# Will this change to a Trainium2 kernel pass its check?

The kernel runs 3 model parts in a row (pe, gru, lumina) on the 8 cores of one Trainium2 chip. It is written with Tile and Bass and kept as a source tree under src/, which a build step joins into one file. The check builds it, runs it in the instruction-level simulator with the race detector on, and compares the outputs with a reference. The source before the change passes.

## The change

~~~diff
--- a/src/gru/layer.py
+++ b/src/gru/layer.py
@@ -1,6 +1,7 @@
 from src.common import tables
 from src.common.lines import Batch
-from src.gru import load, output, steps
+from src.gru import load, output, state, steps
+from src.gru.config import KC
 def prefetch(k):
     up = k.up_done
     for items, mark in ((load.input_weights(k), up[0]), (load.recurrent_weights(k), up[3]), (load.output_weights(k), up[5])):
@@ -12,9 +13,18 @@
         k.pool.after(line, mark)
     load.small(k, batch)
     return batch
-def run(k, y, small, between=()):
-    sb = k.sb
-    g = steps.run(k, y, small, between)
+class Entry:
+    def __init__(self, k, small):
+        self.k, self.g, self.small, self.spread = k, steps.Steps(), small, None
+    def chunk(self, c, mark):
+        if c == 0:
+            steps.first_state(self.k, self.g, self.small)
+        if c < KC:
+            self.spread = state.spread_input(self.k, c, mark)
+        self.last = mark
+def run(k, entry, between=()):
+    sb, g = k.sb, entry.g
+    steps.run(k, g, entry.spread, entry.last, between)
     tables.use(k, tables.ATTENTION)
     late = output.rows(k, g, 4, 2, 0, [(k.dve, g.mul_n[5])], sb.g_y1[:, 1])
     return g, late, lambda: output.rows(k, g, 0, 4, 2, [(k.act, g.sig_z[5])], sb.g_y1[:, 0])
--- a/src/gru/state.py
+++ b/src/gru/state.py
@@ -1,14 +1,12 @@
 from src.common.names import P
 from src.gru.config import EACH, FIRST_BLOCK, KC, SEQ, STEPS
 BANK_A, BANK_B = 5, 6
-def spread_input(k, y):
-    nc, sb = k.nc, k.sb
-    k.dve.after(k.dve, y[KC - 1])
-    for c in range(KC):
-        src = sb.pe_y0[:, c, SEQ * FIRST_BLOCK : SEQ * (FIRST_BLOCK + STEPS)].rearrange("p (s b) -> p s b", b=SEQ)
-        dst = sb.g_xT[:, c].rearrange("p s (two b) -> p s two b", two=2)
-        inst = nc.vector.tensor_copy(dst, src.unsqueeze(2).broadcast_to([P, STEPS, 2, SEQ]))
-    return k.dve.mark(inst)
+def spread_input(k, c, mark):
+    sb = k.sb
+    src = sb.pe_y0[:, c, SEQ * FIRST_BLOCK : SEQ * (FIRST_BLOCK + STEPS)].rearrange("p (s b) -> p s b", b=SEQ)
+    dst = sb.g_xT[:, c].rearrange("p s (two b) -> p s two b", two=2)
+    k.dve.after(k.dve, mark)
+    return k.dve.mark(k.nc.vector.tensor_copy(dst, src.unsqueeze(2).broadcast_to([P, STEPS, 2, SEQ])))
 def compact(k, g, s):
     k.dve.after(k.act, g.heads[s + 1])
     k.dve.after(k.dve, g.tails[s + 1])
--- a/src/gru/steps.py
+++ b/src/gru/steps.py
@@ -21,12 +21,14 @@
             rhs = by_gate[:, cols, EACH * j : EACH * (j + 1)]
             inst = nc.tensor.matmul(out[32 * j : 32 * j + 32, 0:n], lhsT=k.sb.k_ones[0:1, 0:32], rhs=rhs, start=False, stop=True, skip_group_check=True)
     return k.pe.mark(inst)
-def input_part(k, g, s):
-    sb, x = k.sb, k.sb.g_xT[:, :, s]
+def input_r(k, g, s):
+    sb = k.sb
     k.pe.after(k.dve, g.mul_n.get(s - 2))
-    products(k, x, sb.g_w_in, "r", sb.bank(BANKS_A[s % 2]), True, sb.g_b_in[:, :])
+    products(k, sb.g_xT[:, :, s], sb.g_w_in, "r", sb.bank(BANKS_A[s % 2]), True, sb.g_b_in[:, :])
+def input_zn(k, g, s):
+    sb = k.sb
     k.pe.after(k.act, g.sig_z.get(s - 2))
-    return products(k, x, sb.g_w_in, "z n", sb.bank(BANKS_B[s % 2]), True, sb.g_b_in[:, :])
+    return products(k, sb.g_xT[:, :, s], sb.g_w_in, "z n", sb.bank(BANKS_B[s % 2]), True, sb.g_b_in[:, :])
 def keep_xn(k, g, s, mark):
     sb = k.sb
     k.act.after(k.pe, mark)
@@ -63,30 +65,31 @@
     g.new[s] = k.dve.mark(k.nc.vector.tensor_add(sb.g_h[:, (s + 1) % 2], sb.g_n[:, :], sb.g_u[:, :]))
     k.act.after(k.dve, g.new[s])
     k.dve.after(k.dve, g.new[s])
-def run(k, y, small, between):
-    nc, sb = k.nc, k.sb
-    g = Steps()
+def first_state(k, g, small):
     small.done(k.dve)
     small.done(k.pe)
-    first = k.dve.mark(nc.vector.tensor_copy(sb.g_h[:, 0], sb.g_hb[:, :]))
-    g.turned[0], g.heads[0], g.tails[0] = state.turn(k, 0, [(k.dve, y[7])])
-    spread = state.spread_input(k, y)
+    first = k.dve.mark(k.nc.vector.tensor_copy(k.sb.g_h[:, 0], k.sb.g_hb[:, :]))
+    g.turned[0], g.heads[0], g.tails[0] = state.turn(k, 0, [])
+    k.dve.after(k.dve, first)
+def run(k, g, spread, y_last, between):
     for i in range(2):
         k.stream.wait(k.pe, f"g_w_in{i}")
     k.pe.after(k.dve, spread)
-    k.dve.after(k.dve, first)
-    keep_xn(k, g, 0, input_part(k, g, 0))
+    k.pe.after(k.dve, y_last)
+    input_r(k, g, 0)
+    keep_xn(k, g, 0, input_zn(k, g, 0))
     for i in range(8):
         k.stream.wait(k.pe, f"g_w_back{i}")
     for s in range(STEPS):
         ready = gates(k, g, s, state_part(k, g, s))
         if s + 1 < STEPS:
-            mark = input_part(k, g, s + 1)
+            mark = input_zn(k, g, s + 1)
         if s < len(between):
             between[s]()
         g.turned[s + 1], g.heads[s + 1], g.tails[s + 1] = state.turn(k, s + 1, [(k.dve, ready)])
         keep_state(k, g, s)
         if s + 1 < STEPS:
+            input_r(k, g, s + 1)
             keep_xn(k, g, s + 1, mark)
         g.compact[s] = state.compact(k, g, s)
     return g
--- a/src/lumina/attention.py
+++ b/src/lumina/attention.py
@@ -10,7 +10,7 @@
     for h in range(HEADS):
         ps = sb.bank(BANKS_MAX[h])
         for t in range(TILES):
-            inst = nc.tensor.matmul(ps[:, t * TOKENS : (t + 1) * TOKENS], lhsT=sb.l_qa[0:64, h, t * P : (t + 1) * P], rhs=sb.l_ka[0:64, h], start=True, stop=True)
+            inst = nc.tensor.matmul(ps[:, t * TOKENS : (t + 1) * TOKENS], lhsT=sb.l_qa[:, h, t * P : (t + 1) * P], rhs=sb.l_ka[:, h], start=True, stop=True)
         k.dve.after(k.pe, k.pe.mark(inst))
         maxima[h] = k.dve.mark(nc.vector.reduce_max(out=sb.l_m2[:, 2 * h : 2 * h + 2], in_=ps.rearrange("p (t n) -> p t n", t=TILES), axis=AXIS.X))
     ring = softmax.Pass(BANK_ROWS)
@@ -20,7 +20,7 @@
         ps = sb.bank(BANKS_SCORE[h])
         k.pe.after(k.act, rows[h])
         for t in range(TILES):
-            inst = nc.tensor.matmul(ps[:, t * TOKENS : (t + 1) * TOKENS], lhsT=sb.l_ka[0:65, h, t * P : (t + 1) * P], rhs=sb.l_qa[0:65, h], start=True, stop=True)
+            inst = nc.tensor.matmul(ps[:, t * TOKENS : (t + 1) * TOKENS], lhsT=sb.l_ka[:, h, t * P : (t + 1) * P], rhs=sb.l_qa[:, h], start=True, stop=True)
         k.act.after(k.pe, k.pe.mark(inst))
         probs[h] = k.act.mark(nc.scalar.activation(out=sb.l_PT[:, h].rearrange("p t n -> p (t n)"), in_=ps, func=ACT.Exp, scale=SCALE))
     for h in range(HEADS):
--- a/src/lumina/enter.py
+++ b/src/lumina/enter.py
@@ -3,7 +3,7 @@
 from src.common.names import ALU, P
 from src.lumina import load, mod
 from src.lumina.config import EPS, KC, SHIFT_A, XC
-BANK_X, BANK_N, BANKS_ANGLES = 5, 6, (0, 1)
+BANK_X, BANK_N, BANKS_ANGLES = 5, 6, (4, 7)
 def turn(k, rows, mark, bank, out, copier):
     ps = k.sb.bank_bf(bank)[:, 0 : XC * 32]
     k.pe.after(*mark)
@@ -33,15 +33,23 @@
     k.pool.after(k.dve, turn(k, sb.l_n[0:32, :], (k.dve, n), BANK_N, sb.l_nT[:, :, :], k.dve))
     k.x.gather("nall", sb.l_nall[:, :, :, :].rearrange("p r c t -> p r (c t)"), sb.l_nT[:, :, :].rearrange("p c t -> p (c t)"), (k.pool, "mod"))
     return x
-def prepare(k):
-    nc, sb = k.nc, k.sb
+def load_angles(k):
     batch = Batch(k.tc, "l_angles")
+    k.pool.after(k.pe, k.down_done)
     load.angles(k, batch)
-    nc.vector.memset(sb.l_va[:, :, :, :], 1.0)
-    ones = k.dve.mark(nc.vector.memset(sb.l_ka[64:65, :, :], 1.0))
+    return batch
+def tables(k, batch, free):
+    sb = k.sb
+    for line, mark in free:
+        k.pe.after(line, mark)
     batch.done(k.pool)
     jobs = [(sb.l_angn[:, i], out[:, :].rearrange("p (c s b) -> p s c b", s=2, b=16)) for i, out in enumerate((sb.l_cosT, sb.l_sinT))]
-    return rope.tables(k, jobs, sb.l_angx, BANKS_ANGLES), ones
+    return rope.tables(k, jobs, sb.l_angx, BANKS_ANGLES)
+def blank(k):
+    nc, sb = k.nc, k.sb
+    nc.vector.memset(sb.l_qa[64:128, :, :], 0.0)
+    nc.vector.memset(sb.l_ka[64:128, :, :], 1.0)
+    return k.dve.mark(nc.vector.memset(sb.l_va[:, :, :, :], 1.0))
 def spread(k, gains):
     nc, sb = k.nc, k.sb
     k.x.arrived(k.dve, "nall")
--- a/src/lumina/layer.py
+++ b/src/lumina/layer.py
@@ -10,18 +10,23 @@
     def __init__(self, k):
         self.k, self.mark = k, None
         self.silu = mod.condition(k)
+        self.batch, self.angles = enter.load_angles(k), None
     def part(self, first, count):
         self.mark = mod.columns(self.k, self.silu, first, count)
         if first + count == 9:
             mod.send(self.k, self.mark)
-    def calls(self):
-        return [lambda: None, lambda: None] + [lambda i=i: self.part(3 * i, 3) for i in range(3)]
-def run(k, g, late, early, y1):
+    def turn_angles(self, first):
+        self.angles = enter.tables(self.k, self.batch, first)
+        self.k.pe.after(self.k.act, self.angles)
+    def calls(self, first):
+        free = []
+        return [lambda: free.extend(first()), lambda: self.turn_angles(free)] + [lambda i=i: self.part(3 * i, 3) for i in range(3)]
+def run(k, g, late, early, angles, y1):
     sb = k.sb
     x = enter.norm_and_send(k, g, late)
     y1.send(k, 64, 32, sb.g_y1[0:32, 1], (k.act, late))
     y1.send(k, 0, 64, sb.g_y1[0:64, 0], (k.act, early()))
-    angles, ones = enter.prepare(k)
+    ones = enter.blank(k)
     h = enter.spread(k, mod.gains(k))
     turns, v = project.run(k, h, angles, ones)
     mixed = attention.run(k, turns, v)
--- a/src/lumina/plan.py
+++ b/src/lumina/plan.py
@@ -20,10 +20,10 @@
     ("l_nT", L0 + 1536, (P, 6, 32), BF, "l_in", "l_in"),
     ("l_nall", L0 + 2304, (P, 8, 6, 32), BF, "gru_out", "l_in"),
     ("l_xT", L1, (P, 6, 32), BF, "l_in", "l_wo"),
-    ("l_angn", L1 + 384, (P, 2, 2, 32), BF, "l_in", "l_in"),
-    ("l_angx", L0 + 5376, (P, 8, 2, 32, 2), BF, "l_in", "l_in"),
-    ("l_cosT", L1 + 640, (P, 256), BF, "l_in", "l_qkv"),
-    ("l_sinT", L1 + 1152, (P, 256), BF, "l_in", "l_qkv"),
+    ("l_angx", W0 + 84480, (P, 8, 2, 32, 2), BF, "gru", "gru"),
+    ("l_angn", W0 + 86528, (P, 2, 2, 32), BF, "gru", "gru"),
+    ("l_cosT", W0 + 86784, (P, 256), BF, "gru", "l_qkv"),
+    ("l_sinT", W0 + 87296, (P, 256), BF, "gru", "l_qkv"),
     ("l_recv", V0, (P, 8, 384), BF, "l_in", "l_down"),
     ("l_h2all", V0 + 6144, (P, 8, 12, 32), BF, "l_in", "l_ff"),
     ("l_hT", V0 + 12288, (P, 12, 256), BF, "l_in", "l_qkv"),
--- a/src/pe/attention.py
+++ b/src/pe/attention.py
@@ -63,6 +63,7 @@
         for which in range(2):
             k.pe.after(p.turns[i, which].adder, p.turns[i, which].done)
     k.pe.after(k.dve, p.values[last])
+    k.pe.after(k.pool, p.blank)
     tables.use(k, tables.ATTENTION)
     for unit in max_units(k, s, 0):
         unit()
--- a/src/pe/first.py
+++ b/src/pe/first.py
@@ -4,23 +4,22 @@
 LAST = {3: 0, 7: 1, 9: 2}
 def blank(k):
     nc, sb = k.nc, k.sb
-    nc.vector.memset(sb.pe_va[:, :, 64:192], 1.0)
-    nc.vector.memset(sb.pe_qa[64:128, :, :], 0.0)
-    m = k.dve.mark(nc.vector.memset(sb.pe_ka[64:128, :, :], 0.0))
-    k.dve.after(k.dve, m)
-    return k.dve.mark(nc.vector.memset(sb.pe_ka[64:65, :, :], 1.0))
+    k.pool.chain(nc.gpsimd.memset(sb.pe_va[:, :, 64:192], 1.0))
+    k.pool.chain(nc.gpsimd.memset(sb.pe_qa[64:128, :, :], 0.0))
+    return k.pool.chain(nc.gpsimd.memset(sb.pe_ka[64:128, :, :], 1.0))
 def run(k, loads):
     sb = k.sb
     n, p = norm.Norm(), project.Chunks()
-    blank(k)
     loads.consts.done(k.pe)
+    loads.angles.done(k.pool)
+    jobs = [(sb.pe_angn[:, i, c[0] : c[0] + c[1]], columns(out, c)) for c in CHUNKS for i, out in enumerate((sb.pe_cosT, sb.pe_sinT))]
+    tables = rope.tables(k, jobs, sb.pe_angx, (4, 5))
     norm.stats(k, n, 0, loads.x[0])
     norm.rows(k, n, 0)
     norm.stats(k, n, 1, loads.x[1])
     norm.rows(k, n, 1)
     norm.scale(k, n, 0)
     norm.turn(k, n, 0, (0, 1))
-    scaled, bias = project.fold(k, loads.qkv, loads.early)
     marks = {}
     for t in range(2, TILES + 4):
         if t < TILES:
@@ -30,9 +29,7 @@
             norm.scale(k, n, t - 1)
             norm.turn(k, n, t - 1, (0, 1))
         if t == 3:
-            loads.angles.done(k.pool)
-            jobs = [(sb.pe_angn[:, i, c[0] : c[0] + c[1]], columns(out, c)) for c in CHUNKS for i, out in enumerate((sb.pe_cosT, sb.pe_sinT))]
-            tables = rope.tables(k, jobs, sb.pe_angx, (4, 5))
+            scaled, bias = project.fold(k, loads.qkv, loads.early)
         i = LAST.get(t - 3)
         if i is not None:
             project.turn(k, p, i, CHUNKS[i], tables, k.dve if i == 2 else k.pool)
@@ -41,6 +38,6 @@
         if i is not None:
             marks[i] = project.products(k, p, i, CHUNKS[i], [(k.act, n.copied[t - 1]), (k.dve, scaled)])
             project.raw(k, p, i, CHUNKS[i][3], marks[i])
-    k.norms = n
+    k.norms, p.blank = n, blank(k)
     return p
 
--- a/src/pe/layer.py
+++ b/src/pe/layer.py
@@ -12,12 +12,12 @@
         self.x = [Batch(tc, f"x{t}") for t in range(TILES)]
 def start(k):
     loads = Loads(k)
+    load.angles(k, loads.angles)
+    consts.load(k, loads.consts)
     load.x_tiles(k, loads.x)
+    vectors.load_early(k, loads.early)
+    load.projection_weights(k, loads.qkv)
     vectors.load_late(k, loads.late)
-    consts.load(k, loads.consts)
-    load.projection_weights(k, loads.qkv)
-    vectors.load_early(k, loads.early)
-    load.angles(k, loads.angles)
     return loads
 def run(k):
     nc, sb = k.nc, k.sb
@@ -38,9 +38,10 @@
     tables.use(k, tables.GELU)
     act, x2_mark = mlp.up(k, h2)
     tables.use(k, tables.GATES)
+    for line in (k.act, k.dve):
+        k.x.departed(line, k.x.sent)
     gru_layer.prefetch(k)
     lumina_layer.prefetch_early(k)
-    small = gru_layer.small_loads(k, [(k.pe, k.wo_done)])
-    y = mlp.down(k, act, x2_mark)
-    return y, mlp.rows(k, y), small
+    entry = gru_layer.Entry(k, gru_layer.small_loads(k, [(k.pe, k.wo_done)]))
+    return mlp.down(k, act, x2_mark, entry.chunk), entry
 
--- a/src/pe/mlp.py
+++ b/src/pe/mlp.py
@@ -4,7 +4,7 @@
 from src.pe.plan import DN_HEAD
 HC = HIDDEN // P
 BANKS = (0, 1, 2, 3, 6, 7, 4, 5)
-BANKS_ROWS = (6, 7)
+BANKS_ROWS = (4, 7)
 def up(k, ready):
     nc, sb = k.nc, k.sb
     act = {}
@@ -23,7 +23,7 @@
     bias = sb.v_bdls[:, :].unsqueeze(2).broadcast_to([P, KC, OWN])
     k.dve.after(k.dve, ready)
     return act, k.dve.mark(nc.vector.tensor_tensor(out=sb.pe_x2[:, :, :], in0=sb.pe_x2[:, :, :], in1=bias, op=ALU.add))
-def down(k, act, x2_mark):
+def down(k, act, x2_mark, follow):
     nc, sb = k.nc, k.sb
     y = {}
     for m in range(KC):
@@ -42,6 +42,7 @@
         y[m] = k.dve.mark(
             nc.vector.scalar_tensor_tensor(out=sb.pe_y0[:, m], in0=ps, scalar=vectors.col(k, "pe_ls_m", m), in1=sb.pe_x2[:, m], op0=ALU.mult, op1=ALU.add)
         )
+        follow(m, y[m])
     k.down_done = k.pe.n
     return y
 def rows(k, y):
@@ -52,9 +53,8 @@
         nc.tensor.transpose(a[:, m * P : (m + 1) * P], sb.pe_y0[:, m, 0:P], sb.k_ident[:, :])
         inst = nc.tensor.transpose(b[:, m * P : (m + 1) * P], sb.pe_y0[:, m, P:OWN], sb.k_ident[:, :])
     turned = k.pe.mark(inst)
-    for line in (k.act, k.dve):
-        line.after(k.pe, turned)
-        k.x.departed(line, k.x.sent)
+    k.act.after(k.pe, turned)
+    k.dve.after(k.pe, turned)
     wide = k.act.mark(nc.scalar.copy(sb.pe_y0n[:, 0], a))
     return wide, k.dve.mark(nc.vector.tensor_copy(sb.pe_y0n[0:32, 1], b))
 
--- a/src/schedule.py
+++ b/src/schedule.py
@@ -2,18 +2,21 @@
 from src.gru import layer as gru
 from src.lumina import layer as lumina
 from src.pe import layer as pe
+from src.pe import mlp
 def run(k):
     sb = k.sb
     y0, y1, y2 = Rows(k, "y0", 160, 1024), Rows(k, "y1", 96, 768), Rows(k, "y2", 32, 1536)
-    with k.tc.tile_critical(name="pe"):
-        y, (wide, narrow), small = pe.run(k)
-        y0.send(k, 0, 128, sb.pe_y0n[:, 0], (k.act, wide))
-        y0.send(k, 128, 32, sb.pe_y0n[0:32, 1], (k.dve, narrow))
-    with k.tc.tile_critical(name="gru_lumina"):
+    with k.tc.tile_critical(name="trunk"):
+        y, entry = pe.run(k)
         lumina.prefetch_late(k)
         beside = lumina.Beside(k)
-        g, late, early = gru.run(k, y, small, beside.calls())
-        rows = lumina.run(k, g, late, early, y1)
+        def rows_of_y0():
+            wide, narrow = mlp.rows(k, y)
+            y0.send(k, 0, 128, sb.pe_y0n[:, 0], (k.act, wide))
+            y0.send(k, 128, 32, sb.pe_y0n[0:32, 1], (k.dve, narrow))
+            return (k.act, wide), (k.dve, narrow)
+        g, late, early = gru.run(k, entry, beside.calls(rows_of_y0))
+        rows = lumina.run(k, g, late, early, beside.angles, y1)
         y2.send(k, 0, 32, sb.l_yn[:, :], (k.act, rows))
         k.x.departed(k.pool, k.x.sent)
         for out in (y0, y1, y2):
~~~

## Review

The diff merges two critical sections, moves the angle tiles into weight space, moves memsets to the pool engine and splits GRU input products. Which names and byte offsets does src/lumina/plan.py give to the tiles around the moved angle tables?

~~~text
$ cat -n src/lumina/plan.py | sed -n '1,56p'
1	from src.common.names import BF, F32, P
2	from src.pe.plan import A0
3	W0 = 68608
4	V0 = 4096
5	L0, L1 = A0, A0 + 29184 + 18048
6	ROWS = (
7	    ("l_w_qkv", W0, (P, 12, 576), BF, "down", "l_qkv"),
8	    ("l_w_o", W0 + 13824, (P, 2, 1536), BF, "down", "l_wo"),
9	    ("l_w_mod", W0 + 19968, (P, 12, 1152), BF, "gru", "gru"),
10	    ("l_w_gate", W0 + 47616, (P, 12, 512), BF, "gru", "l_ff"),
11	    ("l_w_up", W0 + 59904, (P, 12, 512), BF, "gru", "l_ff"),
12	    ("l_w_down", W0 + 72192, (P, 4, 1536), BF, "gru", "l_down"),
13	    ("l_silu", 3264, (P, 12), BF, "start", "gru"),
14	    ("l_modown", 3296, (P, 9), F32, "start", "gru"),
15	    ("l_mod", 3360, (P, 8, 9), F32, "start", "end"),
16	    ("l_g1", 3648, (P, 12), F32, "start", "end"),
17	    ("l_g2", 3712, (P, 12), F32, "start", "end"),
18	    ("l_th", 3776, (P, 12), F32, "start", "gru"),
19	    ("l_n", L0, (P, 768), BF, "l_in", "l_in"),
20	    ("l_nT", L0 + 1536, (P, 6, 32), BF, "l_in", "l_in"),
21	    ("l_nall", L0 + 2304, (P, 8, 6, 32), BF, "gru_out", "l_in"),
22	    ("l_xT", L1, (P, 6, 32), BF, "l_in", "l_wo"),
23	    ("l_angn", L1 + 384, (P, 2, 2, 32), BF, "l_in", "l_in"),
24	    ("l_angx", L0 + 5376, (P, 8, 2, 32, 2), BF, "l_in", "l_in"),
25	    ("l_cosT", L1 + 640, (P, 256), BF, "l_in", "l_qkv"),
26	    ("l_sinT", L1 + 1152, (P, 256), BF, "l_in", "l_qkv"),
27	    ("l_recv", V0, (P, 8, 384), BF, "l_in", "l_down"),
28	    ("l_h2all", V0 + 6144, (P, 8, 12, 32), BF, "l_in", "l_ff"),
29	    ("l_hT", V0 + 12288, (P, 12, 256), BF, "l_in", "l_qkv"),
30	    ("l_sq", V0 + 18432, (P, 3, 256), BF, "l_qkv", "l_qkv"),
31	    ("l_rs", V0 + 19968, (P, 3, 256), F32, "l_qkv", "l_qkv"),
32	    ("l_ln", V0 + 23040, (P, 3, 256), F32, "l_qkv", "l_qkv"),
33	    ("l_qg", V0 + 26112, (P, 3, 256), BF, "l_qkv", "l_qkv"),
34	    ("l_t1", V0 + 27648, (P, 3, 256), BF, "l_qkv", "l_qkv"),
35	    ("l_t2", V0 + 29184, (P, 3, 256), BF, "l_qkv", "l_qkv"),
36	    ("l_qa", V0 + 30720, (P, 3, 256), BF, "l_in", "l_att"),
37	    ("l_ka", V0 + 32256, (P, 3, 256), BF, "l_in", "l_att"),
38	    ("l_va", V0 + 33792, (P, 2, 3, 128), BF, "l_in", "l_att"),
39	    ("l_PT", V0 + 35328, (P, 3, 2, 256), BF, "l_att", "l_att"),
40	    ("l_lnr", V0 + 38400, (P, 2, 256), F32, "l_att", "l_att"),
41	    ("l_rl", V0 + 40448, (P, 2, 256), F32, "l_att", "l_att"),
42	    ("l_m2", V0 + 42496, (P, 6), F32, "l_att", "l_att"),
43	    ("l_mix", V0 + 42528, (P, 2, 256), BF, "l_att", "l_wo"),
44	    ("l_send", V0 + 43552, (P, 8, 12, 32), BF, "l_wo", "l_down"),
45	    ("l_x2", V0 + 18432, (P, 12, 32), F32, "l_wo", "l_down"),
46	    ("l_x2b", V0 + 19968, (P, 12, 32), BF, "l_wo", "l_wo"),
47	    ("l_c", V0 + 20736, (P, 12, 32), F32, "l_wo", "l_wo"),
48	    ("l_sq2", V0 + 22272, (P, 12, 32), BF, "l_wo", "l_wo"),
49	    ("l_rstd", V0 + 23040, (P, 2, 32), F32, "l_wo", "l_wo"),
50	    ("l_h2", V0 + 23296, (P, 12, 32), BF, "l_wo", "l_wo"),
51	    ("l_hid", V0 + 24064, (P, 4, 256), BF, "l_ff", "l_down"),
52	    ("l_sg", V0 + 26112, (P, 2, 256), F32, "l_ff", "l_ff"),
53	    ("l_c2", V0 + 28160, (P, 12, 32), F32, "l_down", "l_down"),
54	    ("l_y", V0 + 29696, (P, 12, 32), BF, "l_down", "end"),
55	    ("l_yn", V0 + 30464, (32, 1536), BF, "l_down", "end"),
56	)
~~~

l_angx at 68608+84480=153088 abuts l_w_down (140800+12288), and the plan imports A0 from src.pe.plan. Which trunk tiles have what offsets and lifetimes in the same weight region?

~~~text
$ cat -n src/pe/plan.py | sed -n '1,45p'
1	from src.common.names import BF, F32, P
2	W_QKV, W_O, W_UP, W_DN, A0 = 4096, 10240, 26624, 92160, 157696
3	X_TILES = W_DN + 45056
4	DN_HEAD = 20
5	ROWS = (
6	    ("w_qkv", W_QKV, (P, 3, 8, P), BF, "start", "qkv"),
7	    ("w_o", W_O, (P, 8, 1024), BF, "start", "wo"),
8	    ("w_up", W_UP, (P, 8, 8, 512), BF, "start", "up"),
9	    ("w_dn", W_DN, (P, DN_HEAD, 1024), BF, "start", "down"),
10	    ("w_dn_tail", W_DN + DN_HEAD * 2048, (P, 32 - DN_HEAD, 1024), BF, "att", "down"),
11	    ("pe_x", X_TILES, (P, 10, 1024), BF, "start", "qkv"),
12	    ("pe_hT", A0, (P, 8, 1280), BF, "start", "qkv"),
13	    ("pe_hn", A0 + 20480, (P, 2, 1024), BF, "start", "qkv"),
14	    ("pe_qb", A0 + 24576, (P, 2, 512), BF, "start", "qkv"),
15	    ("pe_t1", A0 + 26624, (P, 2, 512), BF, "start", "qkv"),
16	    ("pe_t2", W_DN + 40960, (P, 2, 512), BF, "start", "qkv"),
17	    ("pe_cvb", A0 + 28672, (P, P), F32, "start", "qkv"),
18	    ("pe_qa", A0 + 29184, (P, 2, 1280), BF, "start", "att"),
19	    ("pe_ka", A0 + 34304, (P, 2, 1280), BF, "start", "att"),
20	    ("pe_va", A0 + 39424, (P, 10, 256), BF, "start", "att"),
21	    ("pe_cosT", A0 + 44544, (P, 1280), BF, "start", "qkv"),
22	    ("pe_sinT", A0 + 47104, (P, 1280), BF, "start", "qkv"),
23	    ("pe_mixall", A0 + 49664, (P, 8, 160), BF, "start", "wo"),
24	    ("v_bqkv", A0 + 53504, (1, 3, P), BF, "start", "qkv"),
25	    ("pe_angn", A0 + 52224, (P, 2, 10, 32), BF, "start", "qkv"),
26	    ("pe_angx", W_DN + 43008, (P, 8, 2, 32, 2), BF, "start", "qkv"),
27	    ("pe_PT0", A0, (P, 10, 512), BF, "att", "att"),
28	    ("pe_PT1", A0 + 10240, (P, 10, 512), BF, "att", "att"),
29	    ("pe_m2", A0 + 20480, (P, 2, 8, 2), F32, "att", "att"),
30	    ("pe_m1", A0 + 20608, (P, 2, 8), F32, "att", "att"),
31	    ("pe_ln", A0 + 20672, (P, 512), F32, "att", "att"),
32	    ("pe_rl", A0 + 22720, (P, 512), F32, "att", "att"),
33	    ("pe_mix", A0 + 24768, (P, 8, 160), BF, "att", "wo"),
34	    ("pe_xo", A0 + 44544, (P, 2, 1024), BF, "att", "att"),
35	    ("pe_xT", A0 + 52224, (P, 8, 160), BF, "att", "wo"),
36	    ("pe_x2", A0, (P, 8, 160), F32, "wo", "down"),
37	    ("pe_x2b", A0 + 5120, (P, 8, 160), BF, "wo", "wo"),
38	    ("pe_c", A0 + 7680, (P, 8, 160), F32, "wo", "wo"),
39	    ("pe_sq", A0 + 12800, (P, 8, 160), BF, "wo", "wo"),
40	    ("pe_h2", A0 + 15360, (P, 8, 160), BF, "wo", "up"),
41	    ("pe_rstd", A0 + 17920, (P, 2, 160), F32, "wo", "wo"),
42	    ("pe_hid", A0 + 29184, (P, 32, 160), BF, "up", "down"),
43	    ("pe_y0", A0 + 19200, (P, 8, 160), BF, "down", "gru_out"),
44	    ("pe_y0n", A0 + 21760, (P, 2, 1024), BF, "down", "gru"),
45	)
~~~

Open hazards: w_dn_tail reads, PE waits, banks 4 to 7, memset order, y0 sends. The diff calls rope.tables earlier in the trunk and inside the GRU. Which engines, banks and scratch tiles does rope.tables use, and what waits does it set?

~~~text
$ cat -n src/common/rope.py | sed -n '1,42p'
1	from src.common.names import ALU, P
2	def tables(k, jobs, wide, banks):
3	    nc, sb = k.nc, k.sb
4	    turned, copied = {}, {}
5	    for g, (angles, out) in enumerate(jobs):
6	        n, slot = angles.shape[1], 4 * (g % 2)
7	        k.pool.after(k.pe, turned.get(g - 2))
8	        for h in range(2):
9	            src = angles.unsqueeze(3).broadcast_to([P, n, 32, 2])
10	            spread = k.pool.mark(nc.gpsimd.tensor_copy(wide[:, slot : slot + n, h], src))
11	        ps = sb.bank_bf(banks[g % 2])
12	        k.pe.after(k.pool, spread)
13	        k.pe.after(k.act, copied.get(g - 2))
14	        for t in range(n):
15	            src = wide[:, slot + t].rearrange("p h i two -> p (h i two)")
16	            inst = nc.tensor.transpose(ps[:, t * P : (t + 1) * P], src, sb.k_ident[:, :])
17	        turned[g] = k.pe.mark(inst)
18	        k.act.after(k.pe, turned[g])
19	        copied[g] = k.act.mark(nc.scalar.copy(out, ps[:, 0 : n * P].rearrange("p (t c b) -> p t c b", c=8, b=16)))
20	    return copied[len(jobs) - 1]
21	class Turn:
22	    cos = sin = done = turned = None
23	def rotate(k, raw, raw_mark, n, cos, sin, bank, bank_free, t1, t2, before, outs, adder):
24	    nc, sb, r = k.nc, k.sb, Turn()
25	    r.adder = adder
26	    ps = sb.bank(bank)[:, 0:n]
27	    for line in (k.pe, k.pool):
28	        line.after(*raw_mark)
29	    k.pe.after(*bank_free)
30	    r.turned = k.pe.mark(nc.tensor.matmul(ps, lhsT=sb.k_turn[:, :], rhs=raw, start=True, stop=True))
31	    if before:
32	        k.pool.after(before.adder, before.done)
33	        k.dve.after(before.adder, before.done)
34	    r.cos = k.pool.mark(nc.gpsimd.tensor_mul(t1, raw, cos))
35	    k.dve.after(k.pe, r.turned)
36	    r.sin = k.dve.mark(nc.vector.tensor_mul(t2, ps, sin))
37	    adder.after(k.pool, r.cos)
38	    adder.after(k.dve, r.sin)
39	    for rows, dst in outs:
40	        inst = adder.e.tensor_tensor(out=dst, in0=t1[rows], in1=t2[rows], op=ALU.add)
41	        r.done = k.pool.chain(inst) if adder is k.pool else k.dve.mark(inst)
42	    return r
~~~

The diff moves the ones and zeros memsets to the pool after the projection loop. Which waits and rows do the projections use when writing pe_qa and pe_ka?

~~~text
$ cat -n src/pe/project.py | sed -n '1,80p'
1	from src.common import rope
2	from src.common.names import ACT, ALU, P
3	from src.pe.config import CHUNKS, KC
4	BANK_Q, BANK_K, BANKS_TURN, BANKS_V = 2, 3, (4, 5), (6, 7)
5	def fold(k, weights, early):
6	    nc, sb = k.nc, k.sb
7	    weights.done(k.pe)
8	    early.done(k.pe)
9	    ps, pv = sb.bank(BANK_Q), sb.bank(BANK_K)[:, 0:P]
10	    for i in range(2):
11	        for c in range(KC):
12	            nc.tensor.matmul(ps[:, i : i + 1], lhsT=sb.w_qkv[:, i, c], rhs=sb.v_ba[:, c : c + 1], start=(c == 0), stop=False)
13	        inst = nc.tensor.matmul(ps[:, i : i + 1], lhsT=sb.v_bqkv[:, i], rhs=sb.k_ones[0:1, 0:1], start=False, stop=True)
14	    qk = k.pe.mark(inst)
15	    for c in range(KC):
16	        nc.tensor.matmul(pv, lhsT=sb.v_ba[:, c : c + 1].broadcast_to([P, P]), rhs=sb.w_qkv[:, 2, c], start=(c == 0), stop=False)
17	    v = k.pe.mark(nc.tensor.matmul(pv, lhsT=sb.k_ones[0:1, :], rhs=sb.v_bqkv[:, 2], start=False, stop=True))
18	    early.done(k.dve)
19	    gains = k.dve.mark(nc.vector.tensor_copy(sb.v_gaf[:, :], sb.v_ga[:, :]))
20	    k.dve.after(k.pe, qk)
21	    nc.vector.tensor_copy(sb.v_cqk[:, :], ps[:, 0:2])
22	    k.act.after(k.pe, v)
23	    bias = k.act.mark(nc.scalar.copy(sb.pe_cvb[:, :], pv))
24	    k.dve.after(k.pe, v)
25	    k.dve.after(k.dve, gains)
26	    for c in range(KC):
27	        inst = nc.vector.tensor_scalar_mul(sb.w_qkv[:, :, c], sb.w_qkv[:, :, c], sb.v_gaf[:, c : c + 1])
28	    return k.dve.mark(inst), bias
29	class Chunks:
30	    def __init__(self):
31	        self.raw, self.turns, self.values = {}, {}, {}
32	def products(k, s, i, chunk, ready):
33	    nc, sb = k.nc, k.sb
34	    _, _, t0, n, _, _ = chunk
35	    for line, mark in ready:
36	        k.pe.after(line, mark)
37	    marks = []
38	    for which, bank in enumerate((BANK_Q, BANK_K)):
39	        ps = sb.bank(bank)[:, 0:n]
40	        k.pe.after(k.act, s.raw.get((i - 1, which)))
41	        for c in range(KC):
42	            inst = nc.tensor.matmul(ps, lhsT=sb.w_qkv[:, which, c], rhs=sb.pe_hT[:, c, t0 : t0 + n], start=(c == 0), stop=(c == KC - 1))
43	        marks.append(k.pe.mark(inst))
44	    ps = sb.bank(BANKS_V[i % 2])[:, 0:n]
45	    k.pe.after(k.dve, s.values.get(i - 2))
46	    for t in range(n // P):
47	        for c in range(KC):
48	            at = t0 + t * P
49	            inst = nc.tensor.matmul(ps[:, t * P : (t + 1) * P], lhsT=sb.pe_hT[:, c, at : at + P], rhs=sb.w_qkv[:, 2, c], start=(c == 0), stop=(c == KC - 1))
50	    marks.append(k.pe.mark(inst))
51	    return marks
52	def raw(k, s, i, n, marks):
53	    for which, bank in enumerate((BANK_Q, BANK_K)):
54	        k.act.after(k.pe, marks[which])
55	        before = s.turns.get((i - 1, which))
56	        if before:
57	            k.act.after(k.pool, before.cos)
58	        s.raw[i, which] = k.act.mark(
59	            k.nc.scalar.activation(out=k.sb.pe_qb[:, which, 0:n], in_=k.sb.bank(bank)[:, 0:n], func=ACT.Identity, bias=k.sb.v_cqk[:, which : which + 1], scale=1.0)
60	        )
61	def turn(k, s, i, chunk, tables, adder):
62	    sb = k.sb
63	    _, _, t0, n, _, _ = chunk
64	    cols = slice(t0, t0 + n)
65	    k.pool.after(k.act, tables)
66	    k.dve.after(k.act, tables)
67	    for which, dst in enumerate((sb.pe_qa, sb.pe_ka)):
68	        outs = [(slice(0, 64), dst[0:64, 0, cols]), (slice(64, 128), dst[0:64, 1, cols])]
69	        before = s.turns.get((i - 1, which))
70	        s.turns[i, which] = rope.rotate(
71	            k, sb.pe_qb[:, which, 0:n], (k.act, s.raw[i, which]), n, sb.pe_cosT[:, cols], sb.pe_sinT[:, cols], BANKS_TURN[which],
72	            (k.dve, before.sin if before else None), sb.pe_t1[:, which, 0:n], sb.pe_t2[:, which, 0:n], before, outs, adder,
73	        )
74	def values(k, s, i, chunk, mark, bias):
75	    nc, sb = k.nc, k.sb
76	    _, _, t0, n, _, _ = chunk
77	    ps = sb.bank(BANKS_V[i % 2])[:, 0:n].rearrange("p (t f) -> p t f", f=P)
78	    a, tiles = t0 // P, n // P
79	    k.dve.after(k.pe, mark)
80	    k.dve.after(k.act, bias)
~~~

The diff adds a follower call after each chunk in mlp.down's loop. Which banks, waits and marks do mlp.up, mlp.down and mlp.rows hold?

~~~text
$ cat -n src/pe/mlp.py | sed -n '1,59p'
1	from src.common import vectors
2	from src.common.names import ACT, ALU, P
3	from src.pe.config import HIDDEN, KC, OWN
4	from src.pe.plan import DN_HEAD
5	HC = HIDDEN // P
6	BANKS = (0, 1, 2, 3, 6, 7, 4, 5)
7	BANKS_ROWS = (6, 7)
8	def up(k, ready):
9	    nc, sb = k.nc, k.sb
10	    act = {}
11	    k.pe.after(k.dve, ready)
12	    for j in range(HC):
13	        ps = sb.bank(BANKS[j % 8])[:, 0:OWN]
14	        if j % 4 == 0:
15	            k.stream.wait(k.pe, f"w_up{j // 4}")
16	        k.pe.after(k.act, act.get(j - 8))
17	        for c in range(KC):
18	            inst = nc.tensor.matmul(ps, lhsT=sb.w_up[:, j // 4, c, (j % 4) * P : (j % 4 + 1) * P], rhs=sb.pe_h2[:, c], start=(c == 0), stop=(c == KC - 1))
19	        k.act.after(k.pe, k.pe.mark(inst))
20	        act[j] = k.act.mark(nc.scalar.activation(out=sb.pe_hid[:, j], in_=ps, func=ACT.Gelu_apprx_tanh, bias=vectors.col(k, "pe_b_up", j), scale=1.0))
21	        if j % 4 == 3:
22	            k.up_done[j // 4] = k.pe.n
23	    bias = sb.v_bdls[:, :].unsqueeze(2).broadcast_to([P, KC, OWN])
24	    k.dve.after(k.dve, ready)
25	    return act, k.dve.mark(nc.vector.tensor_tensor(out=sb.pe_x2[:, :, :], in0=sb.pe_x2[:, :, :], in1=bias, op=ALU.add))
26	def down(k, act, x2_mark):
27	    nc, sb = k.nc, k.sb
28	    y = {}
29	    for m in range(KC):
30	        ps = sb.bank(BANKS[m % 4])[:, 0:OWN]
31	        k.pe.after(k.act, act[24 + m % 4])
32	        k.pe.after(k.dve, y.get(m - 4))
33	        for j in range(HC):
34	            if m == 0:
35	                k.pe.after(k.act, act[j])
36	                if j % 4 == 0:
37	                    k.stream.wait(k.pe, f"w_dn{j // 4}")
38	            w = sb.w_dn[:, j] if j < DN_HEAD else sb.w_dn_tail[:, j - DN_HEAD]
39	            inst = nc.tensor.matmul(ps, lhsT=w[:, m * P : (m + 1) * P], rhs=sb.pe_hid[:, j], start=(j == 0), stop=(j == HC - 1))
40	        k.dve.after(k.pe, k.pe.mark(inst))
41	        k.dve.after(k.dve, x2_mark)
42	        y[m] = k.dve.mark(
43	            nc.vector.scalar_tensor_tensor(out=sb.pe_y0[:, m], in0=ps, scalar=vectors.col(k, "pe_ls_m", m), in1=sb.pe_x2[:, m], op0=ALU.mult, op1=ALU.add)
44	        )
45	    k.down_done = k.pe.n
46	    return y
47	def rows(k, y):
48	    nc, sb = k.nc, k.sb
49	    a, b = sb.bank_bf(BANKS_ROWS[0]), sb.bank_bf(BANKS_ROWS[1])[0:32]
50	    for m in range(KC):
51	        k.pe.after(k.dve, y[m])
52	        nc.tensor.transpose(a[:, m * P : (m + 1) * P], sb.pe_y0[:, m, 0:P], sb.k_ident[:, :])
53	        inst = nc.tensor.transpose(b[:, m * P : (m + 1) * P], sb.pe_y0[:, m, P:OWN], sb.k_ident[:, :])
54	    turned = k.pe.mark(inst)
55	    for line in (k.act, k.dve):
56	        line.after(k.pe, turned)
57	        k.x.departed(line, k.x.sent)
58	    wide = k.act.mark(nc.scalar.copy(sb.pe_y0n[:, 0], a))
59	    return wide, k.dve.mark(nc.vector.tensor_copy(sb.pe_y0n[0:32, 1], b))
~~~

Banks 5 and 6 used by state.turn are free once PE passed act[31] in down's m==0 loop; y_last covers banks 0 to 3. The diff moves the angle tables into Beside and before the mod columns. Which banks and marks do condition, columns and send use?

~~~text
$ cat -n src/lumina/mod.py | sed -n '1,33p'
1	from src.common import vectors
2	from src.common.names import ACT, ALU, P
3	from src.lumina.config import GAIN_A, GAIN_M, KC
4	BANK = 7
5	def vector(k, which, c=0, count=1):
6	    at = KC * which + c
7	    return k.sb.l_mod[:, :, :].rearrange("p r j -> p (r j)")[:, at : at + count]
8	def condition(k):
9	    nc, sb = k.nc, k.sb
10	    cond = vectors.col(k, "lumina_cond", 0, KC)
11	    k.dve.after(k.act, k.act.mark(nc.scalar.activation(out=sb.l_th[:, :], in_=cond, func=ACT.Tanh, scale=0.5)))
12	    k.dve.chain(nc.vector.scalar_tensor_tensor(out=sb.l_th[:, :], in0=sb.l_th[:, :], scalar=1.0, in1=cond, op0=ALU.add, op1=ALU.mult))
13	    return k.dve.mark(nc.vector.tensor_scalar_mul(sb.l_silu[:, :], sb.l_th[:, :], 0.5))
14	def columns(k, silu, first, count):
15	    nc, sb = k.nc, k.sb
16	    ps = sb.bank(BANK)
17	    k.pe.after(k.dve, silu)
18	    for j in range(first, first + count):
19	        if j % 3 == 0:
20	            k.stream.wait(k.pe, f"l_mod{j // 3}")
21	        for c in range(KC):
22	            inst = nc.tensor.matmul(ps[:, j : j + 1], lhsT=sb.l_w_mod[:, c, j * P : (j + 1) * P], rhs=sb.l_silu[:, c : c + 1], start=(c == 0), stop=(c == KC - 1))
23	    return k.pe.mark(inst)
24	def send(k, mark):
25	    nc, sb = k.nc, k.sb
26	    k.dve.after(k.pe, mark)
27	    k.pool.after(k.dve, k.dve.mark(nc.vector.tensor_add(sb.l_modown[:, :], sb.bank(BANK)[:, 0:9], vectors.col(k, "lumina_b_mod", 0, 9))))
28	    k.x.gather("mod", sb.l_mod[:, :, :], sb.l_modown[:, :])
29	def gains(k):
30	    nc, sb = k.nc, k.sb
31	    k.x.arrived(k.dve, "mod")
32	    nc.vector.tensor_scalar_add(sb.l_g1[:, :], vector(k, GAIN_A, 0, KC), 1.0)
33	    return k.dve.mark(nc.vector.tensor_scalar_add(sb.l_g2[:, :], vector(k, GAIN_M, 0, KC), 1.0))
~~~

Fold's move and tables' move are open. Where do products and turns fall in the loop?

~~~text
$ cat -n src/pe/first.py | sed -n '1,45p'
1	from src.common import rope
2	from src.pe import norm, project
3	from src.pe.config import CHUNKS, TILES, columns
4	LAST = {3: 0, 7: 1, 9: 2}
5	def blank(k):
6	    nc, sb = k.nc, k.sb
7	    nc.vector.memset(sb.pe_va[:, :, 64:192], 1.0)
8	    nc.vector.memset(sb.pe_qa[64:128, :, :], 0.0)
9	    m = k.dve.mark(nc.vector.memset(sb.pe_ka[64:128, :, :], 0.0))
10	    k.dve.after(k.dve, m)
11	    return k.dve.mark(nc.vector.memset(sb.pe_ka[64:65, :, :], 1.0))
12	def run(k, loads):
13	    sb = k.sb
14	    n, p = norm.Norm(), project.Chunks()
15	    blank(k)
16	    loads.consts.done(k.pe)
17	    norm.stats(k, n, 0, loads.x[0])
18	    norm.rows(k, n, 0)
19	    norm.stats(k, n, 1, loads.x[1])
20	    norm.rows(k, n, 1)
21	    norm.scale(k, n, 0)
22	    norm.turn(k, n, 0, (0, 1))
23	    scaled, bias = project.fold(k, loads.qkv, loads.early)
24	    marks = {}
25	    for t in range(2, TILES + 4):
26	        if t < TILES:
27	            norm.stats(k, n, t, loads.x[t])
28	            norm.rows(k, n, t)
29	        if t - 1 < TILES:
30	            norm.scale(k, n, t - 1)
31	            norm.turn(k, n, t - 1, (0, 1))
32	        if t == 3:
33	            loads.angles.done(k.pool)
34	            jobs = [(sb.pe_angn[:, i, c[0] : c[0] + c[1]], columns(out, c)) for c in CHUNKS for i, out in enumerate((sb.pe_cosT, sb.pe_sinT))]
35	            tables = rope.tables(k, jobs, sb.pe_angx, (4, 5))
36	        i = LAST.get(t - 3)
37	        if i is not None:
38	            project.turn(k, p, i, CHUNKS[i], tables, k.dve if i == 2 else k.pool)
39	            project.values(k, p, i, CHUNKS[i], marks[i][2], bias)
40	        i = LAST.get(t - 1)
41	        if i is not None:
42	            marks[i] = project.products(k, p, i, CHUNKS[i], [(k.act, n.copied[t - 1]), (k.dve, scaled)])
43	            project.raw(k, p, i, CHUNKS[i][3], marks[i])
44	    k.norms = n
45	    return p
~~~

rope.tables uses banks 4 and 5 before norm.stats, and fold uses banks 2 and 3 at t==3. The Lumina matmuls now read all 128 rows of l_qa and l_ka. Which rows does the projection write, with which waits on ones and angles?

~~~text
$ cat -n src/lumina/project.py | sed -n '1,62p'
1	from src.common import norm, rope, vectors
2	from src.common.names import ACT, ALU, P
3	from src.lumina.config import KC, TILES, TOKENS
4	BANKS_MEAN, BANKS_V = (3, 4, 5), (6, 7)
5	LOADS = (("l_qkv0",), ("l_qkv1",), ("l_qkv2", "l_qkv3"))
6	def packs(sb):
7	    low, high = slice(0, 64), slice(64, 128)
8	    return (
9	        ("lumina_gq", [(low, sb.l_qa[0:64, 0]), (high, sb.l_qa[0:64, 1])]),
10	        ("lumina_gk", [(low, sb.l_ka[0:64, 0]), (high, sb.l_ka[0:64, 1])]),
11	        ("lumina_gqk", [(low, sb.l_qa[0:64, 2]), (high, sb.l_ka[0:64, 2])]),
12	    )
13	def product(k, i, h):
14	    nc, sb = k.nc, k.sb
15	    ps = sb.bank(i)[:, 0:TOKENS]
16	    for key in LOADS[i]:
17	        k.stream.wait(k.pe, key)
18	    for c in range(KC):
19	        k.pe.after(k.dve, h[c])
20	        inst = nc.tensor.matmul(ps, lhsT=sb.l_w_qkv[:, c, i * P : (i + 1) * P], rhs=sb.l_hT[:, c], start=(c == 0), stop=(c == KC - 1))
21	    raw = k.pe.mark(inst)
22	    k.act.after(k.pe, raw)
23	    return raw, k.act.mark(nc.scalar.activation(out=sb.l_sq[:, i], in_=ps, func=ACT.Square))
24	def head_norm(k, i, raw, square, gain):
25	    nc, sb = k.nc, k.sb
26	    ms = sb.bank(BANKS_MEAN[i])[:, 0:TOKENS]
27	    k.pe.after(k.act, square)
28	    mean = k.pe.mark(nc.tensor.matmul(ms, lhsT=sb.k_head[:, :], rhs=sb.l_sq[:, i], start=True, stop=True))
29	    m = norm.root(k, BANKS_MEAN[i], TOKENS, mean, 1, sb.k_eps[:, 1:2], sb.l_ln[:, i], sb.l_rs[:, i])
30	    k.dve.after(k.pe, raw)
31	    k.dve.after(k.act, m)
32	    return k.dve.mark(nc.vector.scalar_tensor_tensor(out=sb.l_qg[:, i], in0=sb.bank(i)[:, 0:TOKENS], scalar=vectors.col(k, gain), in1=sb.l_rs[:, i], op0=ALU.mult, op1=ALU.mult))
33	def values(k, t, h):
34	    nc, sb = k.nc, k.sb
35	    ps = sb.bank(BANKS_V[t])[:, 0:192]
36	    k.stream.wait(k.pe, "l_qkv4")
37	    for c in range(KC):
38	        inst = nc.tensor.matmul(ps, lhsT=sb.l_hT[:, c, t * P : (t + 1) * P], rhs=sb.l_w_qkv[:, c, 384:576], start=(c == 0), stop=(c == KC - 1))
39	    k.act.after(k.pe, k.pe.mark(inst))
40	    for head in range(3):
41	        at = 64 * (head % 2)
42	        inst = nc.scalar.copy(sb.l_va[:, t, head, at : at + 64], ps[:, 64 * head : 64 * head + 64])
43	    return k.act.mark(inst)
44	def run(k, h, tables, ones):
45	    sb = k.sb
46	    raws, squares, turns = {}, {}, {}
47	    plan = packs(sb)
48	    k.pe.after(k.act, tables)
49	    raws[0], squares[0] = product(k, 0, h)
50	    raws[1], squares[1] = product(k, 1, h)
51	    normed = {0: head_norm(k, 0, raws[0], squares[0], plan[0][0])}
52	    raws[2], squares[2] = product(k, 2, h)
53	    normed[1] = head_norm(k, 1, raws[1], squares[1], plan[1][0])
54	    k.act.after(k.dve, ones)
55	    values(k, 0, h)
56	    normed[2] = head_norm(k, 2, raws[2], squares[2], plan[2][0])
57	    for i in range(3):
58	        if i == 1:
59	            v = values(k, 1, h)
60	        k.dve.after(k.act, tables)
61	        turns[i] = rope.rotate(k, sb.l_qg[:, i], (k.dve, normed[i]), TOKENS, sb.l_cosT[:, :], sb.l_sinT[:, :], i, (k.dve, normed[i]), sb.l_t1[:, i], sb.l_t2[:, i], None, plan[i][1], k.dve)
62	    return turns, v
~~~

The diff widens the contraction from 64 and 65 rows to 128 rows. Which waits precede the maxima and score matmuls in the Lumina attention?

~~~text
$ cat -n src/lumina/attention.py | sed -n '1,40p'
1	from src.common import softmax
2	from src.common.names import ACT, AXIS, P
3	from src.lumina.config import HEADS, SCALE, TILES, TOKENS
4	BANKS_MAX, BANK_ROWS, BANKS_SCORE, BANKS_OUT = (3, 4, 5), (6, 7), (0, 1, 2), (3, 4, 5)
5	def run(k, turns, v):
6	    nc, sb = k.nc, k.sb
7	    maxima, rows, probs, done = {}, {}, {}, {}
8	    k.pe.after(k.dve, turns[2].done)
9	    k.pe.after(k.act, v)
10	    for h in range(HEADS):
11	        ps = sb.bank(BANKS_MAX[h])
12	        for t in range(TILES):
13	            inst = nc.tensor.matmul(ps[:, t * TOKENS : (t + 1) * TOKENS], lhsT=sb.l_qa[0:64, h, t * P : (t + 1) * P], rhs=sb.l_ka[0:64, h], start=True, stop=True)
14	        k.dve.after(k.pe, k.pe.mark(inst))
15	        maxima[h] = k.dve.mark(nc.vector.reduce_max(out=sb.l_m2[:, 2 * h : 2 * h + 2], in_=ps.rearrange("p (t n) -> p t n", t=TILES), axis=AXIS.X))
16	    ring = softmax.Pass(BANK_ROWS)
17	    for h in range(HEADS):
18	        rows[h] = softmax.max_rows(k, sb.l_m2[:, 2 * h : 2 * h + 2], maxima[h], TILES, ring, sb.l_qa[64:65, h])
19	    for h in range(HEADS):
20	        ps = sb.bank(BANKS_SCORE[h])
21	        k.pe.after(k.act, rows[h])
22	        for t in range(TILES):
23	            inst = nc.tensor.matmul(ps[:, t * TOKENS : (t + 1) * TOKENS], lhsT=sb.l_ka[0:65, h, t * P : (t + 1) * P], rhs=sb.l_qa[0:65, h], start=True, stop=True)
24	        k.act.after(k.pe, k.pe.mark(inst))
25	        probs[h] = k.act.mark(nc.scalar.activation(out=sb.l_PT[:, h].rearrange("p t n -> p (t n)"), in_=ps, func=ACT.Exp, scale=SCALE))
26	    for h in range(HEADS):
27	        k.pe.after(k.dve, maxima[h])
28	        for t in range(TILES):
29	            done[h] = softmax.value_unit(k, sb.bank(BANKS_OUT[h])[:, 0:TOKENS], sb.l_va[:, t, h], sb.l_PT[:, h, t], probs[h], t == 0, t == TILES - 1)
30	    mixed = {}
31	    for group in ((0, 1), (2,)):
32	        outs = [(BANKS_OUT[h], done[h], h == 1) for h in group]
33	        slot = group[0] // 2
34	        m = softmax.inverse_sums(k, outs, TOKENS, sb.l_lnr[:, slot], sb.l_rl[:, slot], (k.dve, None))
35	        k.dve.after(k.act, m)
36	        for h in group:
37	            mine = slice(64 * (h % 2), 64 * (h % 2) + 64)
38	            k.dve.after(k.pe, done[h])
39	            mixed[h] = k.dve.mark(nc.vector.tensor_mul(sb.l_mix[mine, h // 2], sb.bank(BANKS_OUT[h])[mine, 0:TOKENS], sb.l_rl[mine, slot]))
40	    return mixed
~~~

Rows of l_qa are closed: turns[2].done follows the memsets on DVE. The diff defines a function named tables in the enter module and drops prepare. Does that module also use the name tables otherwise?

~~~text
$ cat -n src/lumina/enter.py | sed -n '1,54p'
1	from src.common import consts, rope
2	from src.common.lines import Batch
3	from src.common.names import ALU, P
4	from src.lumina import load, mod
5	from src.lumina.config import EPS, KC, SHIFT_A, XC
6	BANK_X, BANK_N, BANKS_ANGLES = 5, 6, (0, 1)
7	def turn(k, rows, mark, bank, out, copier):
8	    ps = k.sb.bank_bf(bank)[:, 0 : XC * 32]
9	    k.pe.after(*mark)
10	    for c in range(XC):
11	        inst = k.nc.tensor.transpose(ps[:, c * 32 : (c + 1) * 32], rows[:, c * P : (c + 1) * P], k.sb.k_ident[0:32, 0:32])
12	    copier.after(k.pe, k.pe.mark(inst))
13	    copy = k.nc.scalar.copy if copier is k.act else k.nc.vector.tensor_copy
14	    return copier.mark(copy(out.rearrange("p c t -> p (c t)"), ps))
15	def norm_and_send(k, g, rows_mark):
16	    nc, sb = k.nc, k.sb
17	    y = sb.g_y1[0:32, 1]
18	    k.dve.after(k.act, rows_mark)
19	    for i in range(2):
20	        inst = nc.vector.bn_stats(sb.v_st[0:32, 0, i], y[:, 384 * i : 384 * i + 384])
21	    k.dve.chain(inst)
22	    stats = k.dve.mark(nc.vector.bn_aggr(sb.v_mv[0:32, 0], sb.v_st[0:32, 0].rearrange("p a b -> p (a b)")))
23	    rs = sb.v_rs[0:32, 0:1]
24	    k.pool.after(k.dve, stats)
25	    k.pool.chain(nc.gpsimd.tensor_scalar_add(rs, sb.v_mv[0:32, 0, 1:2], EPS))
26	    root = k.pool.mark(consts.inverse_root(k, rs, 1, 32))
27	    k.dve.after(k.pool, root)
28	    k.dve.after(k.dve, stats)
29	    n = k.dve.mark(nc.vector.tensor_scalar(out=sb.l_n[0:32, :], in0=y, scalar1=sb.v_mv[0:32, 0, 0:1], scalar2=rs, op0=ALU.subtract, op1=ALU.mult))
30	    k.pe.after(k.act, g.heads[6])
31	    k.pe.after(k.dve, g.tails[6])
32	    x = turn(k, y, (k.act, rows_mark), BANK_X, sb.l_xT[:, :, :], k.act)
33	    k.pool.after(k.dve, turn(k, sb.l_n[0:32, :], (k.dve, n), BANK_N, sb.l_nT[:, :, :], k.dve))
34	    k.x.gather("nall", sb.l_nall[:, :, :, :].rearrange("p r c t -> p r (c t)"), sb.l_nT[:, :, :].rearrange("p c t -> p (c t)"), (k.pool, "mod"))
35	    return x
36	def prepare(k):
37	    nc, sb = k.nc, k.sb
38	    batch = Batch(k.tc, "l_angles")
39	    load.angles(k, batch)
40	    nc.vector.memset(sb.l_va[:, :, :, :], 1.0)
41	    ones = k.dve.mark(nc.vector.memset(sb.l_ka[64:65, :, :], 1.0))
42	    batch.done(k.pool)
43	    jobs = [(sb.l_angn[:, i], out[:, :].rearrange("p (c s b) -> p s c b", s=2, b=16)) for i, out in enumerate((sb.l_cosT, sb.l_sinT))]
44	    return rope.tables(k, jobs, sb.l_angx, BANKS_ANGLES), ones
45	def spread(k, gains):
46	    nc, sb = k.nc, k.sb
47	    k.x.arrived(k.dve, "nall")
48	    k.dve.after(k.dve, gains)
49	    marks = []
50	    for c in range(KC):
51	        src = sb.l_nall[:, :, c % XC]
52	        dst = sb.l_hT[:, c].rearrange("p (r t) -> p r t", t=32)
53	        marks.append(k.dve.mark(nc.vector.tensor_scalar(out=dst, in0=src, scalar1=sb.l_g1[:, c : c + 1], scalar2=mod.vector(k, SHIFT_A, c), op0=ALU.mult, op1=ALU.add)))
54	    return marks
~~~

The angle load now waits on the pool for down_done. Does load.angles issue on the pool queue?

~~~text
$ cat -n src/lumina/load.py | sed -n '1,21p'
1	def rows(k, name):
2	    return k.ins[name][:, :].rearrange("(k p) n -> p k n", p=128)
3	def projection_weights(k):
4	    ins, sb = k.ins, k.sb
5	    q, key, v = rows(k, "lumina_w_q"), rows(k, "lumina_w_k"), rows(k, "lumina_w_v")
6	    parts = ((0, q[:, :, 0:128]), (128, key[:, :, 0:128]), (256, q[:, :, 128:192]), (320, key[:, :, 128:192]), (384, v))
7	    loads = [(f"l_qkv{i}", sb.l_w_qkv[:, :, at : at + src.shape[2]], src) for i, (at, src) in enumerate(parts)]
8	    loads.append(("l_w_o0", sb.l_w_o[:, 0], ins["lumina_w_o"][0:128, :]))
9	    loads.append(("l_w_o1", sb.l_w_o[0:64, 1], ins["lumina_w_o"][128:192, :]))
10	    return loads
11	def mod_weights(k):
12	    src = rows(k, "lumina_w_mod")
13	    return [(f"l_mod{i}", k.sb.l_w_mod[:, :, 384 * i : 384 * i + 384], src[:, :, 384 * i : 384 * i + 384]) for i in range(3)]
14	def mlp_weights(k):
15	    sb = k.sb
16	    return [(n, dst, rows(k, src)) for n, dst, src in (
17	        ("l_gate", sb.l_w_gate[:, :, :], "lumina_w_gate"), ("l_up", sb.l_w_up[:, :, :], "lumina_w_up"), ("l_down", sb.l_w_down[:, :, :], "lumina_w_down"),
18	    )]
19	def angles(k, batch):
20	    for i, name in enumerate(("lumina_cos", "lumina_sin")):
21	        batch.load(k.nc.gpsimd, k.sb.l_angn[:, i], k.ins[name][:, :].rearrange("(t p) d -> p t d", p=128))
~~~

product now waits on an old angle mark. Which banks does output.rows hold until its ACT copy?

~~~text
$ cat -n src/gru/output.py | sed -n '1,21p'
1	from src.common.names import P
2	from src.gru.config import FIRST_BLOCK, KC, SEQ, UNITS
3	def rows(k, g, first, steps, bank, free, out):
4	    nc, sb = k.nc, k.sb
5	    n, x0 = steps * SEQ, SEQ * (FIRST_BLOCK + first)
6	    ps = sb.bank(bank, 2)[0:n]
7	    for line, mark in free:
8	        k.pe.after(line, mark)
9	    k.pe.after(k.dve, g.compact[first + steps - 1])
10	    for i in range(8):
11	        k.stream.wait(k.pe, f"g_w_o{i}")
12	    for at, width in ((0, 512), (512, 256)):
13	        cols = slice(at, at + width)
14	        for c in range(KC):
15	            lhs = sb.g_hC[:, c, first : first + steps].rearrange("p s b -> p (s b)")
16	            nc.tensor.matmul(ps[:, cols], lhsT=lhs, rhs=sb.g_w_o[:, c, cols], start=(c == 0), stop=False)
17	        for c in range(at // P, (at + width) // P):
18	            nc.tensor.matmul(ps[:, c * P : (c + 1) * P], lhsT=sb.pe_y0[:, c, x0 : x0 + n], rhs=sb.k_ident[:, :], start=False, stop=False)
19	        inst = nc.tensor.matmul(ps[:, cols], lhsT=sb.k_ones[0:1, 0:n], rhs=sb.g_b_o[:, cols], start=False, stop=True)
20	    k.act.after(k.pe, k.pe.mark(inst))
21	    return k.act.mark(nc.scalar.copy(out[0:n], ps[:, 0:UNITS]))
~~~

Late's banks 0 and 1 stay closed because BANK_X's turn waits on that ACT copy; early's banks 2 and 3 are closed by square 0 before product 2.

## Verdict

1. The change merges two critical sections, moves the angle tables, splits the GRU input products and widens Lumina matmuls to 128 rows.
2. Memory: l_angx starts at 68608+84480=153088, where l_w_down ends (140800+12288); l_sinT ends at 155904+512=156416, below A0=157696. These bytes belonged to w_dn_tail; the pool now waits on down_done before loading.
3. state.turn's banks 5 and 6: PE has passed act[31] in down's m==0 loop. y_last covers banks 0 to 3.
4. Banks 4 and 7: turn_angles waits on both y0 copies, then on its ACT copies before mod.columns.
5. Heaviest risk: product's angle wait is now old. Banks 0 and 1 are closed by the BANK_X turn waiting on late; banks 2 and 3 by head_norm waiting on squares[0], behind early's copy on ACT.
6. fold at t==3 precedes copied[3], which products awaits at t=4, closing bank 3.
7. Pool memsets cover rows 64 to 127 and value columns 64 to 191; rotate writes rows 0 to 63, and value columns likely lie outside; PE awaits p.blank. In Lumina rows 65 to 127 multiply 0 by 1; turns[2].done follows the memsets.
8. departed precedes y on DVE, so y0 sends follow it.
9. input_r and input_zn keep mul_n and sig_z waits.
10. It likely passes.

Forecast: passes.

## The check

~~~text
tile_stack_pe_gru_lumina.py: 42 modules, 1594 lines
Relative error of output 0 in the simulator: 2.944e-03
Relative error of output 1 in the simulator: 3.911e-03
Relative error of output 2 in the simulator: 4.379e-03
1 passed
~~~

## What the pass rests on

The changed kernel passed, with relative errors of at most 4.379e-03. The load of l_angn over w_dn_tail rests on the down_done wait. Which library lines name RaceCondition?

~~~text
$ grep -rnE 'RaceCondition|potentially conflicting|detect_race|race_detect' lib/concourse
(library or docs, not printed)
~~~

The timing of that load without its wait depends on what stands ahead on the pool. Which pool waits and gpsimd issues does the changed source hold?

~~~text
$ grep -rnE 'pool\.after|gpsimd\.|done\(k\.pool\)|k\.nc\.gpsimd|nc\.gpsimd' src
src/main.py:17:        self.pool, self.sp = Line(tc, nc.gpsimd, "pool"), Line(tc, nc.sync, "sp")
src/pe/first.py:7:    k.pool.chain(nc.gpsimd.memset(sb.pe_va[:, :, 64:192], 1.0))
src/pe/first.py:8:    k.pool.chain(nc.gpsimd.memset(sb.pe_qa[64:128, :, :], 0.0))
src/pe/first.py:9:    return k.pool.chain(nc.gpsimd.memset(sb.pe_ka[64:128, :, :], 1.0))
src/pe/first.py:14:    loads.angles.done(k.pool)
src/pe/norm.py:18:    k.pool.after(k.dve, s.stats[t])
src/pe/norm.py:19:    k.pool.chain(nc.gpsimd.tensor_scalar_add(rs, sb.v_mv[:, slot, 1:2], EPS))
src/pe/project.py:65:    k.pool.after(k.act, tables)
src/pe/attention.py:57:    k.pool.after(k.dve, s.divided[j, 1])
src/pe/load.py:9:        batch.load(k.nc.gpsimd, k.sb.pe_angn[:, i], k.ins[name][:, :].rearrange("(t p) d -> p t d", p=128))
src/gru/layer.py:13:        k.pool.after(line, mark)
src/gru/load.py:13:    batch.load(nc.gpsimd, sb.g_b_in[:, :], ins["gru_b_in"][:].rearrange("(r n) -> r n", r=1))
src/gru/load.py:14:    batch.load(nc.gpsimd, sb.g_b_o[:, :], ins["gru_b_o"][:].rearrange("(r n) -> r n", r=1))
src/gru/load.py:18:            batch.load(nc.gpsimd, sb.g_hb[at : at + 16, :], ins["gru_h0"][:, EACH * j : EACH * (j + 1)])
src/common/results.py:8:        k.pool.after(*ready)
src/common/consts.py:25:    nc.gpsimd.memset(sb.k_neghalf[:, :], -0.5)
src/common/consts.py:27:        inst = nc.gpsimd.memset(sb.k_eps[:, i : i + 1], eps)
src/common/consts.py:30:    return k.nc.gpsimd.tensor_tensor(out=x, in0=x, in1=k.sb.k_neghalf[0:rows, :].broadcast_to([rows, n]), op=ALU.pow)
src/common/rope.py:7:        k.pool.after(k.pe, turned.get(g - 2))
src/common/rope.py:10:            spread = k.pool.mark(nc.gpsimd.tensor_copy(wide[:, slot : slot + n, h], src))
src/common/rope.py:32:        k.pool.after(before.adder, before.done)
src/common/rope.py:34:    r.cos = k.pool.mark(nc.gpsimd.tensor_mul(t1, raw, cos))
src/common/exchange.py:10:        self.nc.gpsimd.remote_dma_broadcast_einops(dst, src, sem, self.left, **pattern)
src/common/exchange.py:11:        self.sent += self.nc.gpsimd.remote_dma_broadcast_local_sem_inc
src/lumina/reduce.py:10:        k.pool.after(line, mark)
src/lumina/output.py:36:    k.pool.after(k.dve, h2)
src/lumina/mod.py:27:    k.pool.after(k.dve, k.dve.mark(nc.vector.tensor_add(sb.l_modown[:, :], sb.bank(BANK)[:, 0:9], vectors.col(k, "lumina_b_mod", 0, 9))))
src/lumina/enter.py:24:    k.pool.after(k.dve, stats)
src/lumina/enter.py:25:    k.pool.chain(nc.gpsimd.tensor_scalar_add(rs, sb.v_mv[0:32, 0, 1:2], EPS))
src/lumina/enter.py:33:    k.pool.after(k.dve, turn(k, sb.l_n[0:32, :], (k.dve, n), BANK_N, sb.l_nT[:, :, :], k.dve))
src/lumina/enter.py:38:    k.pool.after(k.pe, k.down_done)
src/lumina/enter.py:45:    batch.done(k.pool)
src/lumina/load.py:21:        batch.load(k.nc.gpsimd, k.sb.l_angn[:, i], k.ins[name][:, :].rearrange("(t p) d -> p t d", p=128))
~~~

The lib grep named the RaceCondition class in race_detector.pyi at line 41. In src, line 38 of enter.py is the pool wait on down_done before the angle load. Does the kernel fail once that wait is gone?

load_angles makes the pool wait for down_done before the angle load writes l_angn at bytes 155136 to 155392 of the arena. These bytes lie inside w_dn_tail, which mlp.down reads on PE until its last chunk. Without the wait, the load follows the earlier pool waits, of which small_loads asks for wo_done, a mark made before the down products. The angles can then land in w_dn_tail while PE still reads it for chunk 6, which the race detector likely reports as a data race.

~~~diff
--- a/src/lumina/enter.py
+++ b/src/lumina/enter.py
@@ -35,7 +35,6 @@
     return x
 def load_angles(k):
     batch = Batch(k.tc, "l_angles")
-    k.pool.after(k.pe, k.down_done)
     load.angles(k, batch)
     return batch
 def tables(k, batch, free):
~~~

The build likely succeeds, and the simulator likely stops with a RaceCondition between the l_angn load on the pool queue and w_dn_tail, or else with a read of w_dn_tail bytes last written through l_angn.

~~~text
tile_stack_pe_gru_lumina.py: 42 modules, 1593 lines
E   concourse.bass_interp.WorkerRaceCondition: Worker process crashed during simulation: 1 (exit code 1), 2 (exit code 1), 3 (exit code 1), 4 (exit code 1), 5 (exit code 1), 6 (exit code 1), 7 (exit code 1), 8 (exit code 1)
E   Worker 1 raised bass_rust.RaceCondition: Single-core race (core 0)
E   WRITE(timed_kernel/l_angn_189) without proper synchronization with prior op WRITE(timed_kernel/w_dn_tail_120) that updates stream_5 to 48, but this WRITE only waited on stream_5 >= 16. Both are SDMA packets (numbered per (queue, engine) ring, over the whole run, in the order their producers registered them): prior is packets on HWDGE queue of SP (qSPDynamicHW) engines 0,1,2,3,4,5,6,7,8,9,10,11,12,13,14,15 (#44 on engine 0); current is packets on SWDGE queue 0 (qPoolDynamic) engines 0,1,2,3,4,5,6,7,8,9,10,11,12,13,14,15 (#12 on engine 0): different DMA queues, and nothing but a waited semaphore orders packets across queues. Remedy: wait the earlier DMA's semaphore before issuing the later one.
E   Prior Instruction I-867 :  SP DMACopy wait:S[stream_5]>=32 out=[dt.bfloat16@timed_kernel/w_dn_tail_120_set+8192:[[12288, 128], [1024, 4], [1, 1024]]] in=[dt.bfloat16@pe_w_down_set+3670016:[[1024, 128], [131072, 4], [1, 1024]]] queue=qSPDynamicHW mode=Copy oob_is_err=True cce_op=AluOpType.bypass single_packet=False ant_dge_precooked=True  update:S[stream_5]+=16 layer=timed_kernel
E   Current Instruction I-2409 :  PL DMACopy out=[dt.bfloat16@timed_kernel/l_angn_189_set:[[128, 128], [32, 2], [1, 32]]] in=[dt.bfloat16@lumina_cos_set:[[32, 128], [4096, 2], [1, 32]]] queue=qPoolDynamic mode=Copy oob_is_err=True cce_op=AluOpType.bypass single_packet=False ant_dge_precooked=False  update:S[batch_l_angles]+=16 layer=timed_kernel
E   Prior WRITE AP: PhysicalAccessPattern(ap=[[12288, 128], [1024, 4], [1, 1024]], offset=8192, dtype=dt.bfloat16, dynamic_ap_info=None, memref='timed_kernel/w_dn_tail_120', memsetref='timed_kernel/w_dn_tail_120_set', shape_register=None, bass_ap=None)
E   Current WRITE AP: PhysicalAccessPattern(ap=[[128, 128], [32, 2], [1, 32]], offset=0, dtype=dt.bfloat16, dynamic_ap_info=None, memref='timed_kernel/l_angn_189', memsetref='timed_kernel/l_angn_189_set', shape_register=None, bass_ap=None)
E   Shadow view of prior WRITE:502
E   Shadow view of current WRITE:920
E   Prior Instruction Traceback:
E     File "test_sim_stack_pe_gru_lumina.py", line 1161, in test_tile_stack_pe_gru_lumina
E       _rtest()
E     File "test_sim_stack_pe_gru_lumina.py", line 867, in test_tile_stack_pe_gru_lumina
E       _ret = tile_stack_pe_gru_lumina_kernel(tc, ins, outs)
E     File "src/main.py:35, in tile_stack_pe_gru_lumina_kernel
E       schedule__run(k)
E     File "src/schedule.py:10, in schedule__run
E       y, entry = pe_layer__run(k)
E     File "src/pe/layer.py:33, in pe_layer__run
E       k.stream.push(key, out, in_, [(k.dve, k.norms.rows[pe_config__TILES - 1])])
E     File "src/common/stream.py:14, in push
E       self.sp.e.dma_start(out=out, in_=in_).then_inc(self.sems[lane], 16)
E   Current Instruction Traceback:
E     File "test_sim_stack_pe_gru_lumina.py", line 1161, in test_tile_stack_pe_gru_lumina
E       _rtest()
E     File "test_sim_stack_pe_gru_lumina.py", line 867, in test_tile_stack_pe_gru_lumina
E       _ret = tile_stack_pe_gru_lumina_kernel(tc, ins, outs)
E     File "src/main.py:35, in tile_stack_pe_gru_lumina_kernel
E       schedule__run(k)
E     File "src/schedule.py:12, in schedule__run
E       beside = lumina_layer__Beside(k)
E     File "src/lumina/layer.py:13, in __init__
E       self.batch, self.angles = lumina_enter__load_angles(k), None
E     File "src/lumina/enter.py:38, in lumina_enter__load_angles
E       lumina_load__angles(k, batch)
E     File "src/lumina/load.py:21, in lumina_load__angles
E       batch.load(k.nc.gpsimd, k.sb.l_angn[:, i], k.ins[name][:, :].rearrange("(t p) d -> p t d", p=128))
E     File "src/common/lines.py:23, in load
E       engine.dma_start(out=out, in_=in_).then_inc(self.sem, 16)
E   caused by RuntimeError: in instruction I-2409: OpDebugInfo(OpDebugInfoData { op_name: None, tensorizer_id: None, filename: Some("tile_stack_pe_gru_lumina.py"), lineno: Some(91), bass_funcname: Some("common_lines__Batch.load"), kernel_name: Some("test_tile_stack_pe_gru_lumina:timed_kernel"), 
E   (The other workers' errors are in this exception's `raised`, and on stderr.)
1 failed
~~~

## Why

The change places l_angn in bytes of w_dn_tail, and load_angles in src/lumina/enter.py makes the pool wait for down_done before loading it. That PE mark also stands behind the tail's loads, because mlp.down makes PE wait for the w_dn stream entries in its m == 0 loop. With only this wait removed, the run stopped with RaceCondition: the l_angn write on the pool's DMA queue had waited for stream_5 >= 16, while SP's earlier w_dn_tail write brings stream_5 to 48. The printed report names these two writes, not PE's reads; the runs do not isolate the other waits. To carry away: here the l_angn load into w_dn_tail's bytes passed behind the down_done wait and failed without it, while the source before, which passed, keeps l_angn outside those bytes.

Read before the verdict: src/lumina/plan.py:1-56, src/pe/plan.py:1-45, src/common/rope.py:1-42, src/pe/project.py:1-80, src/pe/mlp.py:1-59, src/lumina/mod.py:1-33, src/pe/first.py:1-45, src/lumina/project.py:1-62, src/lumina/attention.py:1-40, src/lumina/enter.py:1-54, src/lumina/load.py:1-21, src/gru/output.py:1-21.
